# Will this change to a Trainium2 kernel pass its check?

The kernel runs 4 model parts in a row (falcon, t5enc, olmo, t5dec) on the 8 cores of one Trainium2 chip. It is written with Tile and Bass and kept as a source tree under src/, which a build step joins into one file. The check builds it, runs it in the instruction-level simulator with the race detector on, and compares the outputs with a reference. The source before the change passes.

## The change

~~~diff
--- a/src/common/first.py
+++ b/src/common/first.py
@@ -18,14 +18,14 @@
         bits = [i for i in range(16) if mask >> i & 1]
         masks.append(sum(1 << bits[(ENGINES * rank + j) % len(bits)] for j in range(ENGINES)))
     return masks
-def send(k, dram, src):
+def send(k, dst, src, place):
     masks = engine_masks()
-    with k.tc.collective(replica_groups=GROUP, shared_outs=[dram[:, :, :]], sems=1, stream="first", alternate_barrier_sems=True) as cc:
+    with k.tc.collective(replica_groups=GROUP, shared_outs=[dst[:, :, :]], sems=1, stream="first", alternate_barrier_sems=True) as cc:
         for arm in k.tc.SwitchCoreId([mybir.EngineType.Pool], n=ARMS):
             rank, peer, _ = route(arm)
-            cc.remote_dma(dram[rank], src, remote_sem=cc.sems[0], pid=peer.peer_pid, routing_id=peer.peer_routing_id, dma_engine_mask=masks[rank])
+            cc.remote_dma(place(rank), src, remote_sem=cc.sems[0], pid=peer.peer_pid, routing_id=peer.peer_routing_id, dma_engine_mask=masks[rank])
             if rank == 0:
-                cc.wait_inc(cc.sems[0], CORES * ENGINES, acquire=[dram[:, :, :]])
+                cc.wait_inc(cc.sems[0], CORES * ENGINES, acquire=[dst[:, :, :]])
 def on_first(k, emit):
     for arm in k.tc.SwitchCoreId([mybir.EngineType.Pool], n=ARMS):
         if arm.logical % CORES == 0:
--- a/src/common/flip.py
+++ b/src/common/flip.py
@@ -4,19 +4,22 @@
     hown = k.put("hown", [P, part.count, KT, SHARE], BF, skip=part.first * KT * SHARE * 2)
     source = xn[rows, :].rearrange("r (k p) -> r k p" if natural else "r (p k) -> r k p", k=KT)
     banks = k.ring(k.banks[2:4])
+    spread = lambda v, half: v[:, half * 8 : half * 8 + 8].unsqueeze(1).unsqueeze(3).to_broadcast([P, part.count, 8, SHARE])
     for half in range(2):
         flat = banks.next([P, 8, size], BF)
         for i in range(8):
             k.pe.transpose(out=flat[:, i, :], in_=source[:, half * 8 + i, :], identity=k.consts.ident[rows, rows])
-        for i in range(8):
-            kt = half * 8 + i
-            out, in_ = hown[:, :, kt, :], flat[:, i, :].rearrange("p (b t) -> p b t", t=SHARE)
-            if gain is None:
-                k.copy(out, in_)
-            elif bias is None:
-                k.dve.tensor_scalar(out=out, in0=in_, scalar1=gain[:, kt : kt + 1], scalar2=None, op0=ALU.mult)
-            else:
-                k.dve.tensor_scalar(out=out, in0=in_, scalar1=gain[:, kt : kt + 1], scalar2=bias[:, kt : kt + 1], op0=ALU.mult, op1=ALU.add)
+        out, in_ = hown[:, :, half * 8 : half * 8 + 8, :], flat[:].rearrange("p k (s t) -> p s k t", t=SHARE)
+        engine = k.pool if half else k.dve
+        if half:
+            k.act.copy(out, in_)
+            in_ = out
+        if gain is not None:
+            engine.tensor_tensor(out=out, in0=in_, in1=spread(gain, half), op=ALU.mult)
+        elif not half:
+            k.dve.tensor_copy(out, in_)
+        if bias is not None:
+            engine.tensor_tensor(out=out, in0=out, in1=spread(bias, half), op=ALU.add)
     return hown[:].rearrange("p s k t -> p (s k t)")
 def columns_to_rows(k, source, out, tokens, banks):
     for first in range(tokens.start // P, tokens.stop // P, 4):
--- a/src/common/plan.py
+++ b/src/common/plan.py
@@ -36,12 +36,12 @@
     "x1t": _at((HT + 16 * KB, 8, "o_out d_in")),
     "hidf": _at((Y, 24, "o_mlp o_mlp"), (Y, 12, "d_mlp d_mlp")),
     "hidf2": _at((HT, 8, "o_mlp o_mlp")),
-    "squared": _at((WORK, 4, "o_out o_out"), (ROWS, 4, "o_mlp d_mlp")),
-    "squares": _at((WORK + 4 * KB, 2, "o_out o_out"), (ROWS + 4 * KB, 2, "o_mlp d_mlp")),
-    "scale": _at((WORK + 6 * KB, 1, "o_out o_out"), (ROWS + 6 * KB, 1, "o_mlp d_mlp")),
-    "own": _at((WORK + 8 * KB, 1, "o_out o_out"), (ROWS + 8 * KB, 1, "o_mlp d_mlp")),
+    "squared": _at((QKV + 9 * KB, 4, "o_out o_out"), (ROWS, 4, "o_mlp d_mlp")),
+    "squares": _at((QKV + 13 * KB, 2, "o_out o_out"), (ROWS + 4 * KB, 2, "o_mlp d_mlp")),
+    "scale": _at((QKV + 15 * KB, 1, "o_out o_out"), (ROWS + 6 * KB, 1, "o_mlp d_mlp")),
+    "own": _at((QKV, 1, "o_out o_out"), (ROWS + 8 * KB, 1, "o_mlp d_mlp")),
     "own2": _at((ROWS + 9 * KB, 2, "d_in d_mlp")),
-    "temp": _at((WORK + 12 * KB, 8, "o_out o_out"), (ROWS + 12 * KB, 4, "o_mlp d_in")),
+    "temp": _at((WORK + 24 * KB, 8, "o_out o_out"), (ROWS + 12 * KB, 4, "o_mlp d_in")),
     "orow": _at((ROWS + 16 * KB, 4, "d_in d_mlp")),
     "h": _at((HT + 8 * KB, 4, "d_in d_mlp")),
     "qt": _heads(QKV, QKV + 9 * KB),
@@ -57,7 +57,7 @@
     "p": _attn(WORK + 8 * KB, 4),
     "pt": _attn(WORK + 12 * KB, 4),
     "mix": _attn(WORK + 16 * KB, 1),
-    "mixt": _at(*((WORK + 20 * KB, 4, when) for when in ("f_attn f_out", "e_attn e_out", "o_attn o_out", "d_self d_cross"))),
+    "mixt": _at(*((WORK + 20 * KB, 4, when) for when in ("f_attn f_out", "e_attn e_out", "o_attn o_attn", "d_self d_cross"))),
     "band": _at((WORK + 24 * KB, 16, "start f_out"), (WORK + 24 * KB, 12, "e_qkv e_out")),
     "rope": _at((WORK + 24 * KB, 8, "o_in o_qkv")),
     "turned": _at((WORK + 32 * KB, 4, "o_qkv o_qkv")),
@@ -68,7 +68,7 @@
     "ysend": _at((Y + 16 * KB, 8, "start o_out")),
     "yrecv": _at((Y, 16, "f_attn o_out")),
     "stream": _all(STREAM, TOP - STREAM),
-    "early": _at((WORK, 24, "f_mlp e_qkv"), (WORK, 24, "e_mlp o_qkv"), (WORK, 24, "o_mlp d_in")),
+    "early": _at((WORK, 24, "f_mlp e_qkv"), (WORK, 24, "e_mlp o_qkv"), (WORK, 24, "o_out d_in")),
     "late": _at((WORK + 24 * KB, 8, "f_mlp e_in")),
 }
 def check():
--- a/src/common/publish.py
+++ b/src/common/publish.py
@@ -1,10 +1,12 @@
 from src.common import first
-from src.common.chains import idle
+from src.common.chains import idle, until
 from src.common.dims import BF, CORES, D, P, SHARE
-def steps(k, y, part, out, name):
+def steps(k, y, part, out, name, when=None):
     every = k.nc.dram_tensor(name, [CORES, part.size, D], BF)
-    first.send(k, every, y[part.rows, :])
+    first.send(k, every, y[part.rows, :], lambda rank: every[rank])
     yield idle(30.0, True)
+    if when:
+        yield until(when)
     def store():
         for j, block in enumerate(part.blocks):
             dst = out[block * P : (block + 1) * P, :].rearrange("(r t) f -> r t f", t=SHARE)
--- a/src/common/show.py
+++ b/src/common/show.py
@@ -1,6 +1,6 @@
 from src.common import first
 from src.common.chains import busy, idle, until
-from src.common.dims import BF, D, KT, P
+from src.common.dims import BF, CORES, D, HEADS_DIM, KT, P
 def steps(k, x, out, blocks, after=None):
     if after:
         yield until(lambda: after.done)
@@ -15,4 +15,12 @@
         yield busy(1.1)
         first.on_first(k, lambda: k.pool.dma_start(out=out[b * P : (b + 1) * P, :], in_=rows[:]))
         yield idle(3.0)
+def own_columns(k, own, out):
+    flat, mine = k.arena.bank(k.banks[2], [P, 2, P], BF), k.put("own", [P, HEADS_DIM], BF, skip=512)
+    for m in range(2):
+        k.pe.transpose(out=flat[:, m, :], in_=own[:, m, :], identity=k.consts.ident[:])
+    k.dve.tensor_copy(mine[:].rearrange("p (m c) -> p m c", m=2), flat[:])
+    rows = k.put("orow", [P, CORES, HEADS_DIM], BF)
+    first.send(k, rows, mine[:], lambda rank: rows[:, rank, :])
+    first.on_first(k, lambda: k.pool.dma_start(out=out[:, :].rearrange("t (r c) -> t r c", r=CORES), in_=rows[:]))
 
--- a/src/common/vectors.py
+++ b/src/common/vectors.py
@@ -1,8 +1,7 @@
 from src.common.dims import BANK, BF, D, KT, P
-from src.common.loads import burst
 class Vectors:
     def __init__(self, k):
-        self.k, self.used, self.tiles, self.moves = k, 0, [], []
+        self.k, self.used, self.moves = k, 0, []
     def load(self, layer, names, natural=False):
         return {name: self._one(f"{layer}_{name}", natural) for name in names.split()}
     def _one(self, name, natural):
@@ -12,17 +11,15 @@
         tile = self.k.put("vecs", [P, columns], BF, skip=self.used)
         self.used += 32 * ((2 * columns + 31) // 32)
         view = source[:].rearrange("(p k) -> p k", k=KT) if n == D and not natural else source[:].rearrange("(m p) -> p m", p=P)
-        self._note(tile, [(tile[:], view)])
+        self.moves.append((tile[:], view))
         return tile
     def bias_rows(self, names):
         row = self.k.put("brow", [P, BANK], BF)
         at = lambda n, i: (row[32 * n + i : 32 * n + i + 1, :], self.k.ins[names[i]][n * BANK : (n + 1) * BANK].unsqueeze(0))
-        self._note(row, [at(n, i) for i in range(len(names)) for n in range(D // BANK)])
+        self.moves += [at(n, i) for i in range(len(names)) for n in range(D // BANK)]
         return row
-    def _note(self, tile, moves):
-        self.tiles.append(tile)
-        self.moves += moves
     def start(self, queue):
-        burst(self.k, queue, self.k.tc.alloc_semaphore(f"vectors{self.used}"), self.tiles, self.moves)
-        self.tiles, self.moves = [], []
+        for out, in_ in self.moves:
+            queue.dma_start(out=out, in_=in_, allow_slow_non_contiguous=True)
+        self.moves = []
 
--- a/src/common/wide_glu.py
+++ b/src/common/wide_glu.py
@@ -6,7 +6,7 @@
     def __init__(self, k, func, tiles, h, w_gate, w_up, w_down, places):
         self.k, self.func, self.tiles, self.h = k, func, tiles, h
         self.w_gate, self.w_up, self.w_down, self.places, self.pieces = w_gate, w_up, w_down, places, []
-    def up(self):
+    def up(self, first=None):
         k, n = self.k, self.h.shape[-1]
         banks, gates = k.ring(), k.slots("gate", 1024, 2)
         hid = k.put("hid", [P, self.tiles, n], BF)
@@ -17,14 +17,16 @@
             k.act.activation(out=opened[:], in_=gate[:], func=self.func)
             k.dve.tensor_tensor(out=hid[:, m, :], in0=up[:], in1=opened[:], op=ALU.mult)
             if m % 2 or m == self.tiles - 1:
-                first = m - m % 2
+                if first and m == 1:
+                    yield first
+                start = m - m % 2
                 spot, skip = self.places[len(self.pieces)]
-                self.pieces.append((first, columns.spread(k, spot, skip, hid[:, first : m + 1, :])))
+                self.pieces.append((start, columns.spread(k, spot, skip, hid[:, start : m + 1, :])))
             yield busy(2 * KT * n * COLUMN)
     def down(self, outs, tokens):
         k, done = self.k, 0
         total = CORES * self.tiles
-        for i, (first, piece) in enumerate(self.pieces):
+        for i, (_, piece) in enumerate(self.pieces):
             count = piece.shape[2]
             for r in range(CORES):
                 for j in range(count):
--- a/src/falcon/layer.py
+++ b/src/falcon/layer.py
@@ -10,9 +10,13 @@
 from src.falcon import config as c
 def inputs(k):
     x = rows.load_own(k, k.ins["falcon_x"])
-    vecs = k.vectors.load("falcon", "g_a b_a b_q b_k b_v g_m b_m b_up")
-    return x, vecs, k.vectors.bias_rows(["falcon_b_o", "falcon_b_down"])
-def main(k, x, vecs, bias_rows, memory, late):
+    vecs = k.vectors.load("falcon", "g_a b_a b_q b_k b_v")
+    k.vectors.start(k.act)
+    vecs |= k.vectors.load("falcon", "g_m b_m b_up")
+    bias_rows = k.vectors.bias_rows(["falcon_b_o", "falcon_b_down"])
+    k.vectors.start(k.pool)
+    return x, vecs, bias_rows
+def main(k, x, vecs, bias_rows, memory, soon, late):
     k = k.at("f_in", HIGH, "main")
     yield fork(memory)
     yield idle(8.0)
@@ -20,6 +24,7 @@
     k.consts.more()
     k = k.at("f_qkv", LOW)
     gap = alibi.band(k)
+    soon()
     q, keys, v = yield from qkv.steps(k, ht, vecs)
     yield join(memory)
     k = k.at("f_attn", LOW)
--- a/src/olmo/layer.py
+++ b/src/olmo/layer.py
@@ -26,17 +26,16 @@
     yield fork(Side(publish.steps(k, x, OLMO, k.outs[1], "y1_main"), True))
     yield idle(columns.FLIGHT)
     k = k.at("o_out", HIGH)
+    late(k)
     outs = [k.arena.bank(bank, [P, c.TOKENS], F32) for bank in HIGH[:2]]
     for m, out in enumerate(outs):
         yield busy(columns.project(k, k.stream.use("olmo.w_o"), mixed, out[:], m))
     x1t = k.put("x1t", [P, KT, c.TOKENS], BF)
     yield from add_normed(k, xt, outs, vecs["g_a2"], x1t)
-    yield join(before[1])
     k = k.at("o_mlp", HIGH)
-    late(k)
     weights = Columns(k.stream, "w_gate"), Columns(k.stream, "w_up"), lambda i, r, j: k.stream.use(f"olmo.w_down{i}")[:, r, j, :]
     mlp = WideGlu(k, ACT.Silu, c.TILES, x1t, *weights, [("hidf", 0), ("hidf", 8192), ("hidf", 16384), ("hidf2", 0)])
-    yield from mlp.up()
+    yield from mlp.up(join(before[1]))
     y = k.at("d_in").put("xt", [P, KT, c.TOKENS], BF)
     last = Side(block(k.at("o_mlp", LOW), mlp, 1, x1t, y, vecs))
     yield from block(k, mlp, 0, x1t, y, vecs, last)
--- a/src/schedule.py
+++ b/src/schedule.py
@@ -26,7 +26,6 @@
     k.sends, k.receives = k.slots("ysend", 4096, 2), k.at("f_attn").slots("yrecv", 8192, 2)
     k.shared.update(kc=k.put("kc", [P, 2, t5dec_config.MEMORY], BF), vc=k.put("vc", [P, memory.BLOCKS, HEADS_DIM], BF))
     own = falcon.inputs(k.at("f_in"))
-    k.vectors.start(k.sp)
     slots = k.slots("mrow", 4096, 4)
     first = memory.rows_in(k, range(4), slots)
     send(k, "t5dec", t5dec_config.memory_loads(ins))
@@ -34,14 +33,16 @@
     send(k, "falcon", falcon_config.loads(ins))
     load = k.vectors.load
     enc_vecs, olmo_vecs, dec_vecs = load("t5enc", "g_a g_m"), load("olmo", "g_a2 g_m2"), load("t5dec", "g_a g_c g_m", True)
-    k.vectors.start(k.sp)
-    flat = bias.skew(k)
+    flat = bias.skewed(k)
+    def soon():
+        k.vectors.start(k.pool)
+        bias.skew(k, flat)
     def in_falcon(here):
         send(here, "falcon", falcon_config.late_loads(ins))
         send(here, "t5enc", t5enc_config.loads(ins))
     def in_t5enc(here):
         send(here, "olmo", olmo_config.loads(ins))
-    y, tail = yield from falcon.main(k, *own, Side(memory.steps(k, first + others, None)), in_falcon)
+    y, tail = yield from falcon.main(k, *own, Side(memory.steps(k, first + others)), soon, in_falcon)
     y, tail = yield from t5enc.main(k, y, tail, flat, enc_vecs, in_t5enc)
     y, last = yield from olmo.main(k, y, tail, olmo_vecs, lambda here: send(here, "t5dec", t5dec_config.loads(ins)))
     yield from t5dec.main(k, y, last, dec_vecs)
--- a/src/t5dec/layer.py
+++ b/src/t5dec/layer.py
@@ -3,7 +3,7 @@
 from src.common.attention import Attention
 from src.common.chains import Side, busy, fork, idle
 from src.common.dims import ACT, ALU, BF, F32, HEADS_DIM, KT, P
-from src.common.plan import HIGH, LOW, narrow
+from src.common.plan import HIGH, LOW, AttentionBanks
 from src.common.wide_glu import WideGlu
 from src.t5dec import config as c
 N = c.TOKENS
@@ -21,6 +21,7 @@
     keys = yield from heads_of(k, "w_k", h, "kt", 1.0)
     v = values(k, h)
     yield busy(2.1)
+    k.shared["decoder"] = True
     x1 = k.put("own2", [P, 2, N], F32, skip=512)
     h = yield from attend(k, "w_o", q, keys, v, 1, lambda h, qb: k.consts.causal[:, P:], x_own, x1, vecs["g_c"])
     yield fork(Side(show.steps(k.at("d_cross", LOW), y, k.outs[2], range(2), last)))
@@ -36,8 +37,7 @@
     own = k.put("own", [P, 2, N], BF)
     for m in range(2):
         k.dve.tensor_tensor(out=own[:, m, :], in0=outs[m][:], in1=x1[:, m, :], op=ALU.add)
-    full = columns.gather(k, "yf", own[:])
-    yield from show.steps(k, full, k.outs[3], range(1))
+    show.own_columns(k, own, k.outs[3])
 def own_slice(k, x):
     own = k.put("own2", [P, 2, N], BF)
     me = k.pool.partition_id()
@@ -59,7 +59,7 @@
     return v
 def attend(k, name, q, keys, v, key_blocks, band, x, x1, gain):
     mixt = k.put("mixt", [P, 2, N], BF)
-    heads = Attention(k, narrow(HIGH), c.HEAD, q, keys, v, lambda qb: key_blocks, band, 1.0, lambda qb, flat: k.copy(mixt[:], flat[:]))
+    heads = Attention(k, AttentionBanks((4, 0), (6, 2), 7, ()), c.HEAD, q, keys, v, lambda qb: key_blocks, band, 1.0, lambda qb, flat: k.copy(mixt[:], flat[:]))
     yield from heads.steps((0,))
     mixed = columns.gather(k, "mixf", mixt[:])
     yield idle(columns.FLIGHT)
--- a/src/t5dec/memory.py
+++ b/src/t5dec/memory.py
@@ -10,13 +10,12 @@
         k.stream.load(row, [(row[:], k.ins["t5dec_mem"][b * P : (b + 1) * P, :])])
         out.append(row)
     return out
-def steps(k, first, rest):
+def steps(k, rows):
     k = k.at("start", (0, 1, 2, 3))
     memt = [k.put(spot, [P, KT // 2, c.MEMORY], BF) for spot in ("memt", "memt2")]
     flips = k.ring((0, 1))
     for b in range(BLOCKS):
-        row = first[b] if b < len(first) else rest(b)
-        source = row[:].rearrange("r (p k) -> r k p", k=KT)
+        source = rows[b][:].rearrange("r (p k) -> r k p", k=KT)
         for half in range(2):
             flat = flips.next([P, 8, P], BF)
             for i in range(8):
--- a/src/t5enc/bias.py
+++ b/src/t5enc/bias.py
@@ -3,11 +3,11 @@
 from src.t5enc import config as c
 WIDTH = c.DISTANCES - P + 1
 OFFSET = c.TOKENS - P
-def skew(k):
-    flat = k.nc.dram_tensor("t5enc_skew", [c.HEADS, P, WIDTH], BF)
+def skewed(k):
+    return k.nc.dram_tensor("t5enc_skew", [c.HEADS, P, WIDTH], BF)
+def skew(k, flat):
     source = bass.AP(tensor=k.ins["t5enc_pos_bias"][:, :].tensor, offset=P - 1, ap=[[c.DISTANCES, c.HEADS], [-1, P], [1, WIDTH]])
     k.pool.dma_start(out=flat[:, :, :], in_=source)
-    return flat
 def band(k, flat):
     tile = k.put("band", [P, c.HEADS, WIDTH], BF)
     k.pool.dma_start(out=tile[:], in_=flat[:, :, :].rearrange("h p c -> p h c"))
--- a/src/t5enc/layer.py
+++ b/src/t5enc/layer.py
@@ -67,5 +67,5 @@
     mlp = k.shared["tail mlp"]
     yield from mlp.down()
     yield from mlp.rows.finish(mlp.banks)
-    yield fork(Side(publish.steps(k.at("e_mlp", LOW, "publish"), k.shared["y1"], ENC_TAIL, k.outs[1], "y1_tail"), True))
+    yield fork(Side(publish.steps(k.at("e_mlp", LOW, "publish"), k.shared["y1"], ENC_TAIL, k.outs[1], "y1_tail", lambda: "decoder" in k.shared), True))
 
~~~

## Review

The change moves tiles in the placement plan, among them squared, own and temp, and lets early begin at an earlier stage. Which byte ranges and lifetimes does src/common/plan.py set, and how does its check function judge overlaps?

~~~text
$ cat -n src/common/plan.py | sed -n '1,80p'
1	KB = 1024
2	STAGES = (
3	    "start f_in f_qkv f_attn f_out f_mlp e_in e_qkv e_attn e_out e_mlp "
4	    "o_in o_qkv o_attn o_out o_mlp d_in d_self d_cross d_mlp"
5	).split()
6	CONST, ROWS, CROSS, HT, QKV, WORK, Y, STREAM, TOP = (n * KB for n in (0, 6, 26, 34, 66, 82, 123, 147, 207))
7	def _all(offset, size):
8	    return [(offset, size, "start", "d_mlp")]
9	def _at(*places):
10	    return [(offset, int(size * KB), *when.split()) for offset, size, when in places]
11	def _attn(offset, size):
12	    return _at(*((offset, size, when) for when in ("f_attn f_out", "e_attn e_out", "o_attn o_attn", "d_self d_cross")))
13	def _heads(offset, small):
14	    return _at((offset, 4, "f_qkv f_out"), (offset, 4, "e_qkv e_out"), (small, 1, "o_qkv o_attn"), (small, 1, "d_self d_cross"))
15	SPOTS = {
16	    "ident": _all(CONST, 256),
17	    "sel": _all(CONST + 256, 2048),
18	    "pick": _all(CONST + 2304, 128),
19	    "ones": _all(CONST + 2432, 256),
20	    "causal": _all(CONST + 2688, 512),
21	    "eps": _all(CONST + 3200, 32),
22	    "vecs": _all(CONST + 3232, 992),
23	    "onesf": _all(CONST + 4224, 512),
24	    "stat": _all(CONST + 4736, 1408),
25	    "x": _at((ROWS, 8, "start o_out")),
26	    "xn": _at((ROWS + 8 * KB, 4, "start o_out")),
27	    "hown": _at((ROWS + 12 * KB, 4, "start o_out")),
28	    "yrow": _at((ROWS + 16 * KB, 4, "start o_out")),
29	    "kc": _all(CROSS, 4 * KB),
30	    "vc": _all(CROSS + 4 * KB, 4 * KB),
31	    "ht": _at((HT, 32, "start f_attn"), (HT, 24, "f_out e_qkv"), (HT, 8, "e_out o_qkv")),
32	    "ht2": _at((HT + 24 * KB, 8, "f_out e_in"), (HT + 8 * KB, 16, "e_out o_qkv")),
33	    "xt": _at((HT + 24 * KB, 8, "o_in o_mlp"), (HT + 24 * KB, 8, "d_in d_mlp")),
34	    "mixf": _at((HT, 8, "o_attn o_out"), (HT, 4, "d_self d_cross")),
35	    "yf": _at((HT + 8 * KB, 8, "o_out o_mlp"), (HT + 4 * KB, 4, "d_self d_mlp")),
36	    "x1t": _at((HT + 16 * KB, 8, "o_out d_in")),
37	    "hidf": _at((Y, 24, "o_mlp o_mlp"), (Y, 12, "d_mlp d_mlp")),
38	    "hidf2": _at((HT, 8, "o_mlp o_mlp")),
39	    "squared": _at((WORK, 4, "o_out o_out"), (ROWS, 4, "o_mlp d_mlp")),
40	    "squares": _at((WORK + 4 * KB, 2, "o_out o_out"), (ROWS + 4 * KB, 2, "o_mlp d_mlp")),
41	    "scale": _at((WORK + 6 * KB, 1, "o_out o_out"), (ROWS + 6 * KB, 1, "o_mlp d_mlp")),
42	    "own": _at((WORK + 8 * KB, 1, "o_out o_out"), (ROWS + 8 * KB, 1, "o_mlp d_mlp")),
43	    "own2": _at((ROWS + 9 * KB, 2, "d_in d_mlp")),
44	    "temp": _at((WORK + 12 * KB, 8, "o_out o_out"), (ROWS + 12 * KB, 4, "o_mlp d_in")),
45	    "orow": _at((ROWS + 16 * KB, 4, "d_in d_mlp")),
46	    "h": _at((HT + 8 * KB, 4, "d_in d_mlp")),
47	    "qt": _heads(QKV, QKV + 9 * KB),
48	    "kt": _heads(QKV + 4 * KB, QKV + 10 * KB),
49	    "v": _heads(QKV + 8 * KB, QKV + 11 * KB),
50	    "vt": _at((QKV + 12 * KB, 4, "f_qkv f_qkv"), (QKV + 12 * KB, 4, "e_qkv e_qkv")),
51	    "hid": _at((QKV, 12, "f_mlp f_mlp"), (QKV, 4, "e_mlp e_mlp"), (QKV, 4, "o_mlp o_mlp"), (QKV, 4, "d_mlp d_mlp")),
52	    "hid2": _at((QKV + 12 * KB, 4, "f_mlp e_in"), (QKV + 4 * KB, 5, "e_mlp o_out")),
53	    "memt": _at((WORK, 16, "start f_qkv")),
54	    "memt2": _at((Y, 16, "start f_qkv")),
55	    "mrow": _at((QKV, 16, "start f_in")),
56	    "s": _attn(WORK, 8),
57	    "p": _attn(WORK + 8 * KB, 4),
58	    "pt": _attn(WORK + 12 * KB, 4),
59	    "mix": _attn(WORK + 16 * KB, 1),
60	    "mixt": _at(*((WORK + 20 * KB, 4, when) for when in ("f_attn f_out", "e_attn e_out", "o_attn o_out", "d_self d_cross"))),
61	    "band": _at((WORK + 24 * KB, 16, "start f_out"), (WORK + 24 * KB, 12, "e_qkv e_out")),
62	    "rope": _at((WORK + 24 * KB, 8, "o_in o_qkv")),
63	    "turned": _at((WORK + 32 * KB, 4, "o_qkv o_qkv")),
64	    "spin": _at((QKV + 12 * KB, 4, "o_qkv o_qkv")),
65	    "junk": _at((QKV, 1, "o_qkv o_qkv")),
66	    "brow": _at((WORK + 40 * KB, 1, "start e_in")),
67	    "gate": _at(*((WORK + 36 * KB, 4, when) for when in ("e_mlp o_out", "o_mlp d_mlp"))),
68	    "ysend": _at((Y + 16 * KB, 8, "start o_out")),
69	    "yrecv": _at((Y, 16, "f_attn o_out")),
70	    "stream": _all(STREAM, TOP - STREAM),
71	    "early": _at((WORK, 24, "f_mlp e_qkv"), (WORK, 24, "e_mlp o_qkv"), (WORK, 24, "o_mlp d_in")),
72	    "late": _at((WORK + 24 * KB, 8, "f_mlp e_in")),
73	}
74	def check():
75	    at = {s: i for i, s in enumerate(STAGES)}
76	    live = [(name, o, o + n, at[a], at[b]) for name, spots in SPOTS.items() for o, n, a, b in spots]
77	    for i, (name, lo, hi, a, b) in enumerate(live):
78	        assert lo % 32 == 0 and hi <= TOP and a <= b, name
79	        for other, lo2, hi2, a2, b2 in live[:i]:
80	            assert hi <= lo2 or hi2 <= lo or b < a2 or b2 < a, f"{name} and {other} share bytes"
~~~

For o_out the read lines, which are those before the change, set squared at WORK and temp at WORK+12K; the diff sets them at QKV+9K and WORK+24K and lets early at WORK start in o_out. Lines 74 to 80 reject byte overlap by stage. Hazards so far: vector loads without burst, and first.send into orow, a target that lies in on-chip memory. How does src/common/columns.py send, wait and name its collective streams?

~~~text
$ cat -n src/common/columns.py | sed -n '1,68p'
1	from src.common import norms
2	from src.common.dims import ACT, ALU, BF, CORES, D, F32, GROUP, KT, P
3	from src.common.proj import COLUMN, accumulate
4	FLIGHT = 6.5
5	def gather(k, spot, own, squares=None, skip=0):
6	    n = own.shape[-1]
7	    full = k.put(spot, [P, CORES, 2 * n], BF, skip)
8	    outs = [full[:]]
9	    if squares is not None:
10	        every = k.put("squares", [CORES, n], F32, skip=n * 4)
11	        outs.append(every[:])
12	    k.lanes[0] += 1
13	    with k.tc.collective(replica_groups=GROUP, shared_outs=outs, sems=len(outs), stream=(k.channel, "columns", k.lanes[0] % 2)) as cc:
14	        inc = cc.remote_dma_broadcast_einops(full[:], own.rearrange("p m t -> p (m t)"), remote_sem=cc.sems[0], repeat="R p f -> S p R f")
15	        if squares is not None:
16	            cc.remote_dma_broadcast_einops(every[:], squares, remote_sem=cc.sems[1], repeat="R p f -> S (R p) f")
17	            cc.wait_inc(cc.sems[1], inc, acquire=[every[:]])
18	        cc.wait_inc(cc.sems[0], inc, acquire=[full[:]])
19	    full = full[:].rearrange("p r (m t) -> p (r m) t", m=2)
20	    return full if squares is None else (full, every)
21	def spread(k, spot, skip, own):
22	    _, count, n = own.shape
23	    full = k.put(spot, [P, CORES, count * n], BF, skip)
24	    k.lanes[0] += 1
25	    with k.tc.collective(replica_groups=GROUP, shared_outs=[full[:]], sems=1, stream=(k.channel, "columns", k.lanes[0] % 2)) as cc:
26	        inc = cc.remote_dma_broadcast_einops(full[:], own.rearrange("p m t -> p (m t)"), remote_sem=cc.sems[0], repeat="R p f -> S p R f")
27	        cc.wait_inc(cc.sems[0], inc, acquire=[full[:]])
28	    return full[:].rearrange("p r (j t) -> p r j t", j=count)
29	def project(k, w, full, out, m):
30	    accumulate(k, out, [(w.part(kt, m * P, (m + 1) * P), full[:, kt, :]) for kt in range(KT)])
31	    return KT * full.shape[-1] * COLUMN
32	def own_squares(k, x, bank):
33	    n = x.shape[-1]
34	    sq = k.put("squared", [P, 2, n], BF)
35	    k.act.activation(out=sq[:], in_=x, func=ACT.Square)
36	    out, row = k.arena.bank(bank, [1, n], F32), k.put("squares", [1, n], F32)
37	    accumulate(k, out[:], [(k.consts.ones[:, 0:1], sq[:, m, :]) for m in range(2)])
38	    k.dve.tensor_copy(row[:], out[:])
39	    return row[:]
40	def spread_scale(k, every, bank, eps):
41	    n = every.shape[-1]
42	    out = k.arena.bank(bank, [P, n], F32)
43	    k.pe.matmul(out[:], lhsT=k.consts.onesf[0:CORES, :], rhs=every[:], start=True, stop=True)
44	    return root(k, out, eps)
45	def root(k, sums, eps):
46	    scale = k.put("scale", [P, sums.shape[-1]], F32)
47	    norms.inverse_root(k, scale[:], sums[:], 1.0 / D, eps, slice(0, P))
48	    return scale
49	def full_scale(k, x, bank, eps):
50	    n = x.shape[-1]
51	    sq = k.put("squared", [P, KT, n], BF)
52	    k.act.activation(out=sq[:], in_=x, func=ACT.Square)
53	    out = k.arena.bank(bank, [P, n], F32)
54	    accumulate(k, out[:], [(k.consts.ones[:], sq[:, kt, :]) for kt in range(KT)])
55	    return root(k, out, eps)
56	def scaled(k, out, x, scale, parts=4):
57	    step = KT // parts
58	    for lo in range(0, KT, step):
59	        view = scale[:].unsqueeze(1).to_broadcast([P, step, scale.shape[-1]])
60	        k.dve.tensor_tensor(out=out[:, lo : lo + step, :], in0=x[:, lo : lo + step, :], in1=view, op=ALU.mult)
61	def scaled_sum(k, out, base, x, scale):
62	    n = scale.shape[-1]
63	    temps = k.slots("temp", 8 * n, 4)
64	    for i in range(KT // 2):
65	        engine, temp, cols = k.pool if i % 3 == 2 else k.dve, temps.next([P, 2, n], F32), slice(2 * i, 2 * i + 2)
66	        view = scale[:].unsqueeze(1).to_broadcast([P, 2, n])
67	        engine.tensor_tensor(out=temp[:], in0=x[:, cols, :], in1=view, op=ALU.mult)
68	        engine.tensor_tensor(out=out[:, cols, :], in0=base[:, cols, :], in1=temp[:], op=ALU.add)
~~~

src/common/columns.py lines 13 and 25 pass streams with parity lanes and shared_outs. The schedule decides who calls vectors.start and when. Which stages and sides does src/schedule.py set up?

~~~text
$ cat -n src/schedule.py | sed -n '1,47p'
1	from concourse import mybir
2	from src.common.chains import Driver, Side
3	from src.common.consts import Consts
4	from src.common.dims import BF, HEADS_DIM, P
5	from src.common.kernel import Kernel
6	from src.common.vectors import Vectors
7	from src.falcon import config as falcon_config
8	from src.falcon import layer as falcon
9	from src.olmo import config as olmo_config
10	from src.olmo import layer as olmo
11	from src.t5dec import config as t5dec_config
12	from src.t5dec import layer as t5dec
13	from src.t5dec import memory
14	from src.t5enc import bias
15	from src.t5enc import config as t5enc_config
16	from src.t5enc import layer as t5enc
17	ORDERED = {mybir.EngineType.PE, mybir.EngineType.Activation, mybir.EngineType.DVE, mybir.EngineType.Pool}
18	def run(tc, ins, outs):
19	    with tc.sbuf_pool(name="arena", bufs=1) as sbuf, tc.psum_pool(name="banks", bufs=1) as psum, tc.manual_schedule(engines=ORDERED):
20	        driver = Driver()
21	        driver.run(program(Kernel(tc, ins, outs, sbuf, psum)))
22	def program(k):
23	    ins = k.ins
24	    send = lambda here, prefix, loads: k.stream.send(here, [(f"{prefix}.{key}", *rest) for key, *rest in loads])
25	    k.consts, k.vectors = Consts(k), Vectors(k)
26	    k.sends, k.receives = k.slots("ysend", 4096, 2), k.at("f_attn").slots("yrecv", 8192, 2)
27	    k.shared.update(kc=k.put("kc", [P, 2, t5dec_config.MEMORY], BF), vc=k.put("vc", [P, memory.BLOCKS, HEADS_DIM], BF))
28	    own = falcon.inputs(k.at("f_in"))
29	    k.vectors.start(k.sp)
30	    slots = k.slots("mrow", 4096, 4)
31	    first = memory.rows_in(k, range(4), slots)
32	    send(k, "t5dec", t5dec_config.memory_loads(ins))
33	    others = memory.rows_in(k, range(4, memory.BLOCKS), slots)
34	    send(k, "falcon", falcon_config.loads(ins))
35	    load = k.vectors.load
36	    enc_vecs, olmo_vecs, dec_vecs = load("t5enc", "g_a g_m"), load("olmo", "g_a2 g_m2"), load("t5dec", "g_a g_c g_m", True)
37	    k.vectors.start(k.sp)
38	    flat = bias.skew(k)
39	    def in_falcon(here):
40	        send(here, "falcon", falcon_config.late_loads(ins))
41	        send(here, "t5enc", t5enc_config.loads(ins))
42	    def in_t5enc(here):
43	        send(here, "olmo", olmo_config.loads(ins))
44	    y, tail = yield from falcon.main(k, *own, Side(memory.steps(k, first + others, None)), in_falcon)
45	    y, tail = yield from t5enc.main(k, y, tail, flat, enc_vecs, in_t5enc)
46	    y, last = yield from olmo.main(k, y, tail, olmo_vecs, lambda here: send(here, "t5dec", t5dec_config.loads(ins)))
47	    yield from t5dec.main(k, y, last, dec_vecs)
~~~

src/schedule.py lines 17 and 19 fix trace order on PE, Activation, DVE and Pool. Which coroutine order do fork, join, until and idle in src/common/chains.py give?

~~~text
$ cat -n src/common/chains.py | sed -n '1,52p'
1	def busy(us, small=False):
2	    return "busy", us, small
3	def idle(us, small=False):
4	    return "idle", us, small
5	def until(test):
6	    return "until", test, False
7	def fork(side):
8	    return "fork", side, False
9	def join(side):
10	    return "join", side, False
11	class Side:
12	    def __init__(self, steps, small=False):
13	        self.steps, self.small = steps, small
14	        self.ready, self.done, self.test = 0.0, False, always
15	def always():
16	    return True
17	class Driver:
18	    def __init__(self):
19	        self.now, self.chains, self.lost = 0.0, [], 0.0
20	    def run(self, steps):
21	        self.chains.append(Side(steps))
22	        while live := [c for c in self.chains if not c.done]:
23	            live = [c for c in live if c.test()]
24	            ready = [c for c in live if c.ready <= self.now]
25	            if ready:
26	                self._advance(min(ready, key=lambda c: not c.small))
27	            else:
28	                soonest = min(c.ready for c in live)
29	                self.lost, self.now = self.lost + soonest - self.now, soonest
30	    def _advance(self, chain):
31	        chain.test = always
32	        try:
33	            what, value, chain.small = next(chain.steps)
34	        except StopIteration:
35	            chain.done = True
36	            return
37	        if what == "busy":
38	            self.now += value
39	        elif what == "idle":
40	            chain.ready = self.now + value
41	        elif what == "until":
42	            chain.test = value
43	        elif what == "fork":
44	            value.ready = self.now
45	            self.chains.append(value)
46	        else:
47	            self._finish(value)
48	    def _finish(self, chain):
49	        while not chain.done:
50	            assert chain.test(), "joined chain waits for what comes after the join"
51	            self.now = max(self.now, chain.ready)
52	            self._advance(chain)
~~~

The driver in src/common/chains.py takes a ready small chain before the others, and among equals the first in its list. How does the olmo layer use mixt, own and the tail before join(before[1]), at lines 1 to 63?

~~~text
$ cat -n src/olmo/layer.py | sed -n '1,63p'
1	from src.common import columns, publish, show
2	from src.common.attention import Attention
3	from src.common.chains import Side, busy, fork, idle, join
4	from src.common.dims import ACT, ALU, BF, F32, KT, P
5	from src.common.parts import OLMO
6	from src.common.plan import HIGH, LOW, narrow
7	from src.common.renew import as_is
8	from src.common.wide_glu import WideGlu
9	from src.olmo import qkv
10	from src.olmo import config as c
11	from src.olmo.config import Columns
12	def main(k, x, before, vecs, late):
13	    k = k.at("o_in", HIGH, "main")
14	    xt = yield from as_is(k, x, OLMO)
15	    gain, turns = qkv.parameters(k)
16	    k = k.at("o_qkv", HIGH)
17	    q, keys, v = yield from qkv.steps(k, xt, gain, turns)
18	    yield join(before[0])
19	    k = k.at("o_attn", HIGH)
20	    mixt = k.put("mixt", [P, 2, c.TOKENS], BF)
21	    def done(qb, flat):
22	        k.copy(mixt[:, :, qb * P : (qb + 1) * P], flat[:])
23	    heads = Attention(k, narrow(HIGH), c.HEAD, q, keys, v, lambda qb: qb + 1, lambda h, qb: k.consts.causal[:, (1 - qb) * P :], c.SCALE, done)
24	    yield from heads.steps(OLMO.blocks)
25	    mixed = columns.gather(k, "mixf", mixt[:])
26	    yield fork(Side(publish.steps(k, x, OLMO, k.outs[1], "y1_main"), True))
27	    yield idle(columns.FLIGHT)
28	    k = k.at("o_out", HIGH)
29	    outs = [k.arena.bank(bank, [P, c.TOKENS], F32) for bank in HIGH[:2]]
30	    for m, out in enumerate(outs):
31	        yield busy(columns.project(k, k.stream.use("olmo.w_o"), mixed, out[:], m))
32	    x1t = k.put("x1t", [P, KT, c.TOKENS], BF)
33	    yield from add_normed(k, xt, outs, vecs["g_a2"], x1t)
34	    yield join(before[1])
35	    k = k.at("o_mlp", HIGH)
36	    late(k)
37	    weights = Columns(k.stream, "w_gate"), Columns(k.stream, "w_up"), lambda i, r, j: k.stream.use(f"olmo.w_down{i}")[:, r, j, :]
38	    mlp = WideGlu(k, ACT.Silu, c.TILES, x1t, *weights, [("hidf", 0), ("hidf", 8192), ("hidf", 16384), ("hidf2", 0)])
39	    yield from mlp.up()
40	    y = k.at("d_in").put("xt", [P, KT, c.TOKENS], BF)
41	    last = Side(block(k.at("o_mlp", LOW), mlp, 1, x1t, y, vecs))
42	    yield from block(k, mlp, 0, x1t, y, vecs, last)
43	    return y, last
44	def block(k, mlp, b, x1t, y, vecs, then=None):
45	    tokens = slice(b * P, (b + 1) * P)
46	    outs = [k.arena.bank(bank, [P, P], F32) for bank in k.banks[:2]]
47	    yield from mlp.down([out[:] for out in outs], tokens)
48	    if then:
49	        yield fork(then)
50	    yield from add_normed(k, x1t[:, :, tokens], outs, vecs["g_m2"], y[:, :, tokens])
51	def add_normed(k, x, outs, gain, out):
52	    n = out.shape[-1]
53	    own = k.put("own", [P, 2, n], BF)
54	    both = k.put("squared", [P, 2, n], F32, skip=2048)
55	    for m in range(2):
56	        k.act.copy(both[:, m, :], outs[m][:])
57	        k.dve.tensor_scalar(out=own[:, m, :], in0=outs[m][:], scalar1=gain[:, m : m + 1], scalar2=None, op0=ALU.mult)
58	    squares = columns.own_squares(k, both[:], k.banks[3])
59	    full, every = columns.gather(k, "yf", own[:], squares)
60	    yield idle(columns.FLIGHT, True)
61	    scale = columns.spread_scale(k, every, k.banks[2], c.EPS)
62	    columns.scaled_sum(k, out, x, full, scale)
63	    yield idle(2.0)
~~~

The encoder's publish step now waits for the decoder flag. What follows that flag in src/t5dec/layer.py, and which stages and banks are used there?

~~~text
$ cat -n src/t5dec/layer.py | sed -n '1,79p'
1	from concourse import bass
2	from src.common import columns, show
3	from src.common.attention import Attention
4	from src.common.chains import Side, busy, fork, idle
5	from src.common.dims import ACT, ALU, BF, F32, HEADS_DIM, KT, P
6	from src.common.plan import HIGH, LOW, narrow
7	from src.common.wide_glu import WideGlu
8	from src.t5dec import config as c
9	N = c.TOKENS
10	def main(k, y, last, vecs):
11	    k = k.at("d_in", HIGH, "main")
12	    x = y[:, :, 0:N]
13	    x_own = own_slice(k, x)
14	    scale = columns.full_scale(k, x, HIGH[3], c.EPS)
15	    yield busy(1.1)
16	    h = k.put("h", [P, KT, N], BF)
17	    for kt in range(KT):
18	        k.dve.scalar_tensor_tensor(out=h[:, kt, :], in0=x[:, kt, :], scalar=vecs["g_a"][:, kt : kt + 1], in1=scale[:], op0=ALU.mult, op1=ALU.mult)
19	    k = k.at("d_self", HIGH)
20	    q = yield from heads_of(k, "w_q", h, "qt", c.SCALE)
21	    keys = yield from heads_of(k, "w_k", h, "kt", 1.0)
22	    v = values(k, h)
23	    yield busy(2.1)
24	    x1 = k.put("own2", [P, 2, N], F32, skip=512)
25	    h = yield from attend(k, "w_o", q, keys, v, 1, lambda h, qb: k.consts.causal[:, P:], x_own, x1, vecs["g_c"])
26	    yield fork(Side(show.steps(k.at("d_cross", LOW), y, k.outs[2], range(2), last)))
27	    k = k.at("d_cross", HIGH)
28	    q = yield from heads_of(k, "w_cq", h, "qt", c.SCALE)
29	    h = yield from attend(k, "w_co", q, k.shared["kc"], k.shared["vc"], c.MEMORY // P, None, x1, x1, vecs["g_m"])
30	    k = k.at("d_mlp", HIGH)
31	    use = k.stream.use
32	    mlp = WideGlu(k, ACT.Gelu_apprx_tanh, c.TILES, h, use("t5dec.w_gate"), use("t5dec.w_up"), lambda i, r, j: use(f"t5dec.w_down{i}")[:, r, j, :], [("hidf", 0), ("hidf", 4096), ("hidf", 8192)])
33	    yield from mlp.up()
34	    outs = [k.arena.bank(bank, [P, N], F32) for bank in HIGH[:2]]
35	    yield from mlp.down([out[:] for out in outs], slice(0, N))
36	    own = k.put("own", [P, 2, N], BF)
37	    for m in range(2):
38	        k.dve.tensor_tensor(out=own[:, m, :], in0=outs[m][:], in1=x1[:, m, :], op=ALU.add)
39	    full = columns.gather(k, "yf", own[:])
40	    yield from show.steps(k, full, k.outs[3], range(1))
41	def own_slice(k, x):
42	    own = k.put("own2", [P, 2, N], BF)
43	    me = k.pool.partition_id()
44	    k.pool.dma_start(out=own[:], in_=x[:, bass.ds(me * 2, 2), :])
45	    return own
46	def heads_of(k, name, h, spot, scale):
47	    out, banks = k.put(spot, [P, 2, N], BF), k.ring()
48	    for m in range(2):
49	        psum = banks.next([P, N], F32)
50	        cost = columns.project(k, k.stream.use("t5dec." + name), h, psum[:], m)
51	        k.dve.tensor_scalar(out=out[:, m, :], in0=psum[:], scalar1=scale, scalar2=None, op0=ALU.mult)
52	        yield busy(cost)
53	    return out
54	def values(k, h):
55	    v, w, out = k.put("v", [P, 1, HEADS_DIM], BF), k.stream.use("t5dec.w_v"), k.ring(HIGH[2:]).next([P, HEADS_DIM], F32)
56	    for kt in range(KT):
57	        k.pe.matmul(out[:], lhsT=h[:, kt, :], rhs=w.part(kt, 0, HEADS_DIM), start=kt == 0, stop=kt == KT - 1)
58	    k.copy(v[:, 0, :], out[:])
59	    return v
60	def attend(k, name, q, keys, v, key_blocks, band, x, x1, gain):
61	    mixt = k.put("mixt", [P, 2, N], BF)
62	    heads = Attention(k, narrow(HIGH), c.HEAD, q, keys, v, lambda qb: key_blocks, band, 1.0, lambda qb, flat: k.copy(mixt[:], flat[:]))
63	    yield from heads.steps((0,))
64	    mixed = columns.gather(k, "mixf", mixt[:])
65	    yield idle(columns.FLIGHT)
66	    own = k.put("own", [P, 2, N], BF)
67	    for m in range(2):
68	        out = k.arena.bank(HIGH[m], [P, N], F32)
69	        cost = columns.project(k, k.stream.use("t5dec." + name), mixed, out[:], m)
70	        k.dve.tensor_tensor(out=x1[:, m, :], in0=out[:], in1=x[:, m, :], op=ALU.add)
71	        k.dve.tensor_scalar(out=own[:, m, :], in0=x1[:, m, :], scalar1=gain[:, m : m + 1], scalar2=None, op0=ALU.mult)
72	        yield busy(cost)
73	    squares = columns.own_squares(k, x1[:], HIGH[3])
74	    full, every = columns.gather(k, "yf", own[:], squares)
75	    yield idle(columns.FLIGHT, True)
76	    scale = columns.spread_scale(k, every, HIGH[2], c.EPS)
77	    h = k.put("h", [P, KT, N], BF)
78	    columns.scaled(k, h, full, scale)
79	    return h
~~~

The decoder attention's new banks 0 and 2 may collide with the forked olmo block on LOW. How does src/common/wide_glu.py yield in down?

~~~text
$ grep -rnE . src/common/wide_glu.py
1:from src.common import columns
2:from src.common.chains import busy, idle
3:from src.common.dims import ALU, BF, CORES, F32, KT, P
4:from src.common.proj import COLUMN, accumulate
5:class WideGlu:
6:    def __init__(self, k, func, tiles, h, w_gate, w_up, w_down, places):
7:        self.k, self.func, self.tiles, self.h = k, func, tiles, h
8:        self.w_gate, self.w_up, self.w_down, self.places, self.pieces = w_gate, w_up, w_down, places, []
9:    def up(self):
10:        k, n = self.k, self.h.shape[-1]
11:        banks, gates = k.ring(), k.slots("gate", 1024, 2)
12:        hid = k.put("hid", [P, self.tiles, n], BF)
13:        for m in range(self.tiles):
14:            gate, up, opened = banks.next([P, n], F32), banks.next([P, n], F32), gates.next([P, n], F32)
15:            for out, w in ((gate, self.w_gate), (up, self.w_up)):
16:                accumulate(k, out[:], [(w.part(kt, m * P, (m + 1) * P), self.h[:, kt, :]) for kt in range(KT)])
17:            k.act.activation(out=opened[:], in_=gate[:], func=self.func)
18:            k.dve.tensor_tensor(out=hid[:, m, :], in0=up[:], in1=opened[:], op=ALU.mult)
19:            if m % 2 or m == self.tiles - 1:
20:                first = m - m % 2
21:                spot, skip = self.places[len(self.pieces)]
22:                self.pieces.append((first, columns.spread(k, spot, skip, hid[:, first : m + 1, :])))
23:            yield busy(2 * KT * n * COLUMN)
24:    def down(self, outs, tokens):
25:        k, done = self.k, 0
26:        total = CORES * self.tiles
27:        for i, (first, piece) in enumerate(self.pieces):
28:            count = piece.shape[2]
29:            for r in range(CORES):
30:                for j in range(count):
31:                    w = self.w_down(i, r, j)
32:                    for m, out in enumerate(outs):
33:                        k.pe.matmul(out, lhsT=w[:, m * P : (m + 1) * P], rhs=piece[:, r, j, tokens], start=done == 0, stop=done == total - 1)
34:                    done += 1
35:            yield busy(CORES * count * len(outs) * (tokens.stop - tokens.start) * COLUMN)
36:            if i == len(self.pieces) - 2:
37:                yield idle(1.0)
~~~

In down, each piece yields busy, and idle(1.0) follows the last but one. Which banks does each field of the attention bank tuple take in src/common/attention.py, and when does a step yield?

~~~text
$ grep -rnE . src/common/attention.py
1:from src.common.chains import busy
2:from src.common.dims import ALU, BANK, BF, F32, HEADS_DIM, P
3:from src.common.softmax import Softmax
4:class Attention:
5:    def __init__(self, k, banks, e, q, keys, v, key_blocks, band, scale, done):
6:        self.k, self.e, self.q, self.keys, self.v, self.key_blocks, self.band, self.scale, self.done = k, e, q, keys, v, key_blocks, band, scale, done
7:        self.soft, self.heads = Softmax(k), HEADS_DIM // e
8:        self.scores, self.flips, self.mix_bank = k.ring(banks.scores), k.ring(banks.probs), banks.mix
9:        self.pts, self.mixes, self.inverses = k.slots("pt", 2048, 2), k.slots("mix", 512, 2), k.slots("stat", 32, 4, 640)
10:        self.shifts, self.probs, self.ready, self.total, self.out, self.mixed = {}, {}, {}, {}, {}, []
11:    def steps(self, blocks):
12:        work = [(qb, h) for qb in blocks for h in range(self.heads)]
13:        for i in range(len(work) + 3):
14:            if i < len(work):
15:                self._score(*work[i])
16:            if 0 < i <= len(work):
17:                self._weigh(*work[i - 1])
18:            while self.mixed:
19:                self._hand_on(self.mixed.pop())
20:            if 1 < i <= len(work) + 1:
21:                self._flip(*work[i - 2])
22:            if i > 2:
23:                self._mix(*work[i - 3])
24:            yield busy(0.2 + 0.19 * self.key_blocks(work[min(i, len(work) - 1)][0]))
25:        self._hand_on(self.mixed.pop())
26:    def _score(self, qb, h):
27:        k, e, n = self.k, self.e, self.key_blocks(qb)
28:        m, row, keys = h * e // P, h * e % P, n * P
29:        s = self.scores.next([P, keys], F32)
30:        for lo in range(0, keys, BANK):
31:            hi = min(lo + BANK, keys)
32:            k.pe.matmul(s[:, lo:hi], lhsT=self.q[row : row + e, m, qb * P : (qb + 1) * P], rhs=self.keys[row : row + e, m, lo:hi], start=True, stop=True)
33:        if h == 0:
34:            self.total[qb] = self.soft.sums(self.heads)
35:        self.shifts[qb, h] = self.soft.shifted(s, keys, self.band(h, qb), self.scale) if self.band else self.soft.plain(s, keys)
36:    def _weigh(self, qb, h):
37:        self.probs[qb, h] = self.soft.exponentials(*self.shifts.pop((qb, h)), self.total[qb][:, h : h + 1])
38:    def _flip(self, qb, h):
39:        k, p, n = self.k, self.probs.pop((qb, h)), self.key_blocks(qb)
40:        flat, pt = self.flips.next([P, n, P], BF), self.pts.next([P, n, P], BF)
(63 lines in all)
~~~

Scores and flips each take a ring of banks. What are HIGH, LOW, narrow and the fields of AttentionBanks at the end of src/common/plan.py?

~~~text
$ cat -n src/common/plan.py | sed -n '74,87p'
74	def check():
75	    at = {s: i for i, s in enumerate(STAGES)}
76	    live = [(name, o, o + n, at[a], at[b]) for name, spots in SPOTS.items() for o, n, a, b in spots]
77	    for i, (name, lo, hi, a, b) in enumerate(live):
78	        assert lo % 32 == 0 and hi <= TOP and a <= b, name
79	        for other, lo2, hi2, a2, b2 in live[:i]:
80	            assert hi <= lo2 or hi2 <= lo or b < a2 or b2 < a, f"{name} and {other} share bytes"
81	LOW, HIGH = (0, 1, 2, 3), (4, 5, 6, 7)
82	class AttentionBanks:
83	    def __init__(self, scores, probs, mix, proj):
84	        self.scores, self.probs, self.mix, self.proj = scores, probs, mix, proj
85	WIDE = AttentionBanks((0, 2), (4, 5), 6, (7,))
86	def narrow(half):
87	    return AttentionBanks(half[:1], half[2:3], half[3], half)
~~~

What cost per column does src/common/proj.py set, and how is an accumulation emitted?

~~~text
$ grep -rnE . src/common/proj.py
1:from src.common.chains import busy
2:from src.common.dims import BF, CORES, F32, KT, P, SHARE
3:COLUMN = 1 / 1950
4:def gathered(ht):
5:    return ht[:].rearrange("p r (b k t) -> p r b k t", k=KT, t=SHARE)
6:def moving(ht, chunk, kt):
7:    return gathered(ht)[:, :, chunk[0] : chunk[1], kt, :].rearrange("p r b t -> p b r t")
8:def in_order(k, ht, count):
9:    out = k.put("xt", [P, KT, count * P], BF)
10:    for b in range(count):
11:        view = out[:, :, b * P : (b + 1) * P].rearrange("p k (r t) -> p k r t", r=CORES)
12:        source = gathered(ht)[:, :, b].rearrange("p r k t -> p k r t")
13:        k.dve.tensor_copy(view[:, 0 : KT // 2], source[:, 0 : KT // 2])
14:        k.act.copy(view[:, KT // 2 :], source[:, KT // 2 :])
15:    return out
16:def accumulate(k, out, pairs):
17:    last = len(pairs) - 1
18:    for i, (lhsT, rhs) in enumerate(pairs):
19:        k.pe.matmul(out, lhsT=lhsT, rhs=rhs, start=i == 0, stop=i == last)
20:def transposed(k, w, columns, ht, chunk, done, banks):
21:    n = (chunk[1] - chunk[0]) * P
22:    for m in columns:
23:        out = banks.next([P, n], F32)
24:        accumulate(k, out[:], [(w.part(kt, m * P, (m + 1) * P), moving(ht, chunk, kt)) for kt in range(KT)])
25:        done(m, out)
26:        yield busy(KT * n * COLUMN)
~~~

The olmo side's last piece is traced at T+7.3 to T+9.4, main is ready at T+8.5 and then yields only busy, so bank 0 is retaken before src/olmo/layer.py lines 56 and 57 read it. What do the docs say of a placed tile whose predecessor still has accesses?

~~~text
$ grep -rnE 'offset=.*(tile|slot)|manual_schedule|overlap.*(tile|offset)|tile.*(released|release).*' docs
(library or docs, not printed)
~~~

The docs grep pointed to the section on tile offsets in docs/trainium-docs/programming-models/02-tile.md. Does a first write wait also for accesses of the earlier tile that are traced after it?

~~~text
$ cat -n docs/trainium-docs/programming-models/02-tile.md | sed -n '46,66p'
(library or docs, not printed)
~~~

For tiles placed with offset=, the page says that the first write is held back until every tile written before on those bytes has been used for the last time. Does the build meet a contradiction with the written order on bank 0?

## Verdict

1. The change gives decoder attention score banks (4, 0) instead of 4. Head 1's score then takes bank 0 in src/common/attention.py lines 29 to 32.
2. The forked olmo block holds banks 0 and 1 (src/olmo/layer.py lines 41 and 46) until lines 56 and 57 read them. Before, self-attention used banks 4, 6 and 7, so it never met them.
3. With T the fork: the side's pieces cost 8*2*2*128/1950 = 2.1 each. Three end at T+6.3, idle 1.0 gives T+7.3, the fourth ends at T+9.4. Main waits 6.5 and 2.0, so it is ready at T+8.5. Neither chain is small then, so the driver takes the first in its list, main, and it yields only busy until the gather after attention. Lines 56 and 57 are therefore traced after head 1.
4. The score write waits for the ACT and DVE reads. These stand behind attention's later work on ordered engines (src/schedule.py line 17), likely including softmax work that needs this score: a cycle.
5. Stage ranges in the new plan show no overlap for early, own, squares and temp. The join at m == 1 precedes hidf.
6. Still open, weighed lower: Pool and ACT vector loads, the in-place flip, the point-to-point send into orow.

Forecast: deadlock.

## The check

~~~text
tile_stack_falcon_t5_olmo_t5dec_b.py: 45 modules, 1552 lines
E   concourse.bass_interp.DeadlockException: Deadlock detected!
E   Tile stream_929_5739 (needed by I-8230, InstRemoteWaitInc from src/common/loads.py:2) is waiting for a slot of tag 'offset=195072 bytes=7680 bufs=1 align_bytes=32' of pool 'arena' (bufs=1); live tiles on the bytes of that tag's free slots: stream_922_5704.
E   Tile stream_930_5744 (needed by I-8235, InstRemoteWaitInc from src/common/loads.py:2) is waiting for a slot of tag 'offset=202752 bytes=5120 bufs=1 align_bytes=32' of pool 'arena' (bufs=1); live tiles on the bytes of that tag's free slots: stream_922_5704.
E   Tile stream_931_5749 (needed by I-8240, InstRemoteWaitInc from src/common/loads.py:2) is waiting for a slot of tag 'offset=150528 bytes=8192 bufs=1 align_bytes=32' of pool 'arena' (bufs=1); all of that tag's slots are held by stream_923_5709.
E   Tile stream_932_5755 (needed by I-8245, InstRemoteWaitInc from src/common/loads.py:2) is waiting for a slot of tag 'offset=158720 bytes=8192 bufs=1 align_bytes=32' of pool 'arena' (bufs=1); all of that tag's slots are held by stream_924_5714.
E   Tile stream_933_5761 (needed by I-8250, InstRemoteWaitInc from src/common/loads.py:2) is waiting for a slot of tag 'offset=166912 bytes=4096 bufs=1 align_bytes=32' of pool 'arena' (bufs=1); live tiles on the bytes of that tag's free slots: stream_925_5719.
E   Tile bank_1046_6928 (needed by I-6929, InstMatmult from src/common/attention.py:32) is waiting for a slot of tag 'offset=0 bytes=2048 bufs=1 align_bytes=32' of pool 'banks' (bufs=1); all of that tag's slots are held by bank_1015_6625.
E   If the tiles on a line above must be live at the same time, raise bufs= for their tag or give some of them another tag.
E   If tiles on the same bytes must be live at the same time, give one of them other bytes, for example with offset= or a larger ring window.
Core 0 deadlocked waiting for tile slot stream_929_5739 (space=SB, bytes=983040, tag=Some("offset=195072 bytes=7680 bufs=1 align_bytes=32_arena_95")) in I-8230
Core 0 deadlocked waiting for tile slot stream_930_5744 (space=SB, bytes=655360, tag=Some("offset=202752 bytes=5120 bufs=1 align_bytes=32_arena_95")) in I-8235
Core 0 deadlocked waiting for tile slot stream_931_5749 (space=SB, bytes=1048576, tag=Some("offset=150528 bytes=8192 bufs=1 align_bytes=32_arena_95")) in I-8240
Core 0 deadlocked waiting for tile slot stream_932_5755 (space=SB, bytes=1048576, tag=Some("offset=158720 bytes=8192 bufs=1 align_bytes=32_arena_95")) in I-8245
Core 0 deadlocked waiting for tile slot stream_933_5761 (space=SB, bytes=524288, tag=Some("offset=166912 bytes=4096 bufs=1 align_bytes=32_arena_95")) in I-8250
Core 0 deadlocked waiting for tile slot bank_1046_6928 (space=PSUM, bytes=262144, tag=Some("offset=0 bytes=2048 bufs=1 align_bytes=32_banks_98")) in I-6929
(cores stuck: [0]; every core's waits and its program are in check.log)
1 failed
~~~

## Finding the cause

The message fits a cycle on bank 0: bank_1046, needed by the matmul at src/common/attention.py:32, waits for bank_1015. Does a second score bank from the upper half for self-attention, with (4, 0) kept for cross-attention, remove it?

The message names bank_1046 at PSUM offset 0, needed by the matmul of src/common/attention.py line 32, waiting for bank_1015; the stream tiles likely only queue behind it. The change's AttentionBanks((4, 0), ...) in attend of src/t5dec/layer.py puts the second score on bank 0. The olmo side block holds bank 0 (src/olmo/layer.py line 46) until add_normed reads it at lines 56 and 57. After the side's fork main is ready at T+8.5, before the fourth piece ends at T+9.4, and then yields only busy through self-attention, so those reads are written later. ACT and DVE keep the written order, and their attention work ahead of the reads likely needs this very score. Self-attention has one key block, a 128-column score of 512 bytes, and bank 5 is free for it.

~~~diff
--- a/src/t5dec/layer.py
+++ b/src/t5dec/layer.py
@@ -59,7 +59,8 @@
     return v
 def attend(k, name, q, keys, v, key_blocks, band, x, x1, gain):
     mixt = k.put("mixt", [P, 2, N], BF)
-    heads = Attention(k, AttentionBanks((4, 0), (6, 2), 7, ()), c.HEAD, q, keys, v, lambda qb: key_blocks, band, 1.0, lambda qb, flat: k.copy(mixt[:], flat[:]))
+    banks = AttentionBanks((4, 5) if key_blocks == 1 else (4, 0), (6, 2), 7, ())
+    heads = Attention(k, banks, c.HEAD, q, keys, v, lambda qb: key_blocks, band, 1.0, lambda qb, flat: k.copy(mixt[:], flat[:]))
     yield from heads.steps((0,))
     mixed = columns.gather(k, "mixf", mixt[:])
     yield idle(columns.FLIGHT)
~~~

The build should find no cycle on bank 0, and the kernel likely passes. Cross-attention takes banks 0 and 1 only after the side block's reads at lines 56 and 57 are written, during the idle after the self-attention gather. The points left open in the review, chiefly the vector loads and the orow send, could still show in the run.

~~~text
tile_stack_falcon_t5_olmo_t5dec_b.py: 45 modules, 1553 lines
Relative error of output 0 in the simulator: 5.224e-03
Relative error of output 1 in the simulator: 6.659e-03
Relative error of output 2 in the simulator: 7.666e-03
Relative error of output 3 in the simulator: 8.632e-03
1 passed
~~~

## Why

The change let decoder attention in src/t5dec/layer.py alternate score banks 4 and 0. In self-attention the second score fell on bank 0, which the forked olmo block had taken (src/olmo/layer.py line 46) and whose reads, lines 56 and 57, were by the driver's times written later. The build stopped: bank_1046, needed by the matmul at src/common/attention.py line 32, waited for bank_1015. The same message listed waiting stream tiles; the runs do not isolate their part, nor the instructions that close the cycle. With only self-attention's second score bank changed from 0 to 5, and (4, 0) kept for cross-attention, the kernel passed.

In these runs, a self-attention score on a bank that the forked block still held failed, while self-attention scores on upper banks, 4 alone or 4 and 5, held.

Read before the verdict: src/common/plan.py:1-80, src/common/columns.py:1-68, src/schedule.py:1-47, src/common/chains.py:1-52, src/olmo/layer.py:1-63, src/t5dec/layer.py:1-79, src/common/plan.py:74-87, docs/trainium-docs/programming-models/02-tile.md:46-66.
